# Will this change to a Trainium2 kernel pass its check?

The kernel runs 3 model parts in a row (bitnet, griffin, tinyllama) on the 8 cores of one Trainium2 chip. It is written with Tile and Bass and kept as a source tree under src/, which a build step joins into one file. The check builds it, runs it in the instruction-level simulator with the race detector on, and compares the outputs with a reference. The source before the change passes.

## The change

~~~diff
--- a/src/bitnet/down.py
+++ b/src/bitnet/down.py
@@ -19,7 +19,7 @@
 def run(f, b, w, g):
     nc, ys, zs = f.nc, (b.y0, b.y1, b.y2), (g.z0, g.z1)
     with section(f, "bitnet_down") as s:
-        for piece, far in ((0, 0), (0, 1), (1, 0), (1, 1), (2, 0), (3, 0)):
+        for piece, far in ((0, 0), (1, 0), (2, 0), (3, 0), (0, 1), (1, 1)):
             for j, out in enumerate(outputs(f)):
                 feed(f, b, w, j, out, piece, far)
         ready = [f.pe.up([feed(f, b, w, j, out, piece, 1) for piece in (2, 3)][-1]) for j, out in enumerate(outputs(f))]
--- a/src/griffin/down.py
+++ b/src/griffin/down.py
@@ -12,12 +12,9 @@
         outs = f.banks[0][:, :256], f.banks[4][:, :256]
         weights = (w.wmd0, w.wmd1, w.wmd2, w.wmd3)
         outputs = [(out, weights, i) for i, out in enumerate(outs)]
-        for piece in range(4):
-            for side in (0, 1):
-                if piece == 3 and side:
-                    break
-                for output in outputs:
-                    half(f, output, landed, piece, side, first=piece == side == 0)
+        for piece, side in ((0, 0), (1, 0), (2, 0), (0, 1), (3, 0), (1, 1), (2, 1)):
+            for output in outputs:
+                half(f, output, landed, piece, side, first=piece == side == 0)
         ready = [f.pe.up(half(f, output, landed, 3, 1, last=True)) for output in outputs]
         s.finish(f.pe, f.pe.at, *weights, *flat(landed))
         for i, y in enumerate(ys):
--- a/src/schedule.py
+++ b/src/schedule.py
@@ -55,9 +55,10 @@
         down.clear_repeats(f, w)
         attend.last_softmaxes(f, m)
         f.stream.load("behind_mix1", hidden[4:], behind=[m.mixG1])
-        for h in (2, 3):
-            mix_out.early(f, m, w, h - 2)
-            attend.last_values(f, m, h)
+        attend.last_values(f, m, 2)
+        attend.last_values(f, m, 3)
+        mix_out.early(f, m, w, 0)
+        mix_out.early(f, m, w, 1)
         exchange_heads(wire, mixed[2:], mine[2:])
     f.stream.load("behind_mix3", lower[:1], behind=[m.mixG3])
     lift.turn_own(f, m)
@@ -100,20 +101,20 @@
         exchange(wire, (g.uG0, g.uG1), (g.u0, g.u1), home=[(lambda r: own[r], back.own[:]), (lambda r: shared[r], back.shared[:])])
     warm.wait(f, "u", 8)
     with gather(f, spreads=[g.mG0, g.mG1]) as wire:
-        f.stream.load("behind_u", hidden[1:], behind=g.uG1)
+        f.stream.load("behind_u", hidden[1:3], behind=g.uG1)
         gates.run(f, g, w)
         exchange(wire, (g.mG0, g.mG1), (g.m0, g.m1))
     tiny_prepare.mask(f, e)
     f.ids.read(f.nc.scalar)
-    warm.wait(f, "m", 20)
+    warm.wait(f, "m", 40)
     with gather(f, spreads=[g.zG0, g.zG1, g.stats]) as wire:
-        f.stream.load("behind_m", tiny_loads.keys_values(f, tw), behind=g.mG1)
+        f.stream.load("behind_m", hidden[3:], behind=g.mG1)
         griffin_mix_out.run(f, g, w, (b.y0, b.y1))
         exchange(wire, (g.zG0, g.zG1), (g.zb0, g.zb1), row=(g.stats, g.row))
     warm.wait(f, "z1", 12)
     landings = (g.hidG0, g.hidG1, g.hidG2, g.hidG3)
     with gather(f, spreads=landings) as wire:
-        f.stream.load("behind_z1", griffin_loads.down(f, w) + [k], behind=g.zG1[:1])
+        f.stream.load("behind_z1", [k] + griffin_loads.down(f, w), behind=g.zG1[:1])
         griffin_gate_up.run(f, g, w)
         pieces = [Piece(landing, hid[:]) for landing, hid in zip(landings, (g.hid0, g.hid1, g.hid2, g.hid3))]
         wire.hops(pieces, ((1, 0), (2, 0), (1, 1), (2, 1), (1, 2), (2, 2), (1, 3), (2, 3)))
@@ -123,7 +124,7 @@
     warm.wait(f, "hid2", 6)
     back, own = f.place("griffin_back", griffin_back.PLAN), griffin_back.landing(f)
     with gather(f, spreads=[t.xG, e.stats], home=[own[:]]) as wire:
-        f.stream.load("behind_hid2", tiny_loads.queries(f, tw), behind=g.hidG3)
+        f.stream.load("behind_hid2", tiny_loads.keys_values(f, tw) + tiny_loads.queries(f, tw), behind=g.hidG3)
         griffin_down.run(f, g, w, e)
         griffin_back.turn(f, g, back)
         exchange(wire, (t.xG,), (e.z,), row=(e.stats, e.row), home=[(lambda r: own[r], back.own[:])])
@@ -138,6 +139,7 @@
         tiny_attend.run(f, t)
         wire.send(t.mixG[:], t.mix[:], "R p j b -> S p j R b")
     griffin_back.store(f, own)
+    warm.wait(f, "mix3", 18, bank=5)
     with gather(f, sends=[t.yG[:LAST]]) as wire:
         tiny_mix_out.run(f, t, w)
         wire.send(t.yG[:LAST], t.y[:LAST, :], EACH)
--- a/src/tinyllama/attend.py
+++ b/src/tinyllama/attend.py
@@ -3,6 +3,7 @@
 from src.common.lines import section
 from src.common.softmax import soften
 from src.tinyllama.config import OWN
+OP = mybir.AluOpType
 ROWS = (128, 64)
 def run(f, t):
     with section(f, "tinyllama_attend") as s:
@@ -47,22 +48,38 @@
     s.finish(f.act, b, f.banks[2])
     return a, b
 def mix(f, t, s, turned):
-    nc, out = f.nc, f.banks[0]
+    nc, tiles = f.nc, [(f.banks[0], q) for q in range(4)] + [(f.banks[3], q) for q in range(2)]
     nc.tensor.wait_ge(f.dve.sem, turned[0])
     nc.tensor.wait_ge(f.act.sem, turned[1])
-    for pair in range(12):
+    for first in (0, 4):
         for j in range(6):
-            for b in (0, 1):
-                cols, rows = slice(16 * pair + 8 * b, 16 * pair + 8 * b + 8), slice(64 * b, 64 * b + 64)
-                lhsT, rhs = (t.v[:, 2 * pair + b, 64 * j : 64 * (j + 1)], t.pT[:, j, cols]) if j < 5 else (t.v2[:], t.pTn[:, cols])
-                inst = nc.tensor.matmul(out[rows, cols], lhsT=lhsT, rhs=rhs, start=j == 0, stop=j == 5)
-    n = f.pe.up(inst)
-    s.finish(f.pe, n, t.v, t.v2, t.pT, t.pTn)
-    view = out[:, :192].rearrange("p (q b j h) -> p b h j q", q=12, b=2, h=2)
-    mixed = t.mix[:].rearrange("p j (q b) -> p b j q", b=2)
+            for g in range(first, min(first + 4, 6)):
+                bank, q = tiles[g]
+                rows, sequences = slice(32 * g, 32 * g + 32), slice(4 * g, 4 * g + 4)
+                if j < 5:
+                    lhsT, rhs = t.pT[:, j, rows], t.v[:, sequences, 64 * j : 64 * (j + 1)]
+                else:
+                    lhsT, rhs = t.pTn[:, rows], t.v2[:].unsqueeze(1).broadcast_to([24, 4, 64])
+                out = bank[32 * q : 32 * q + 32, :256].rearrange("p (b e) -> p b e", b=4)
+                inst = nc.tensor.matmul(out, lhsT=lhsT, rhs=rhs, start=j == 0, stop=j == 5)
+        ready = f.pe.up(inst)
+        nc.vector.wait_ge(f.pe.sem, ready)
+        rows, sel = (128, t.sel0) if first == 0 else (64, t.sel1)
+        for k in range(4):
+            part, own = tiles[first][0][:rows, 64 * k : 64 * (k + 1)], t.own[:rows, k : k + 1]
+            if k == 0:
+                n = f.dve.up(nc.vector.tensor_scalar(out=sel[:rows], in0=part, scalar1=own, scalar2=None, op0=OP.mult))
+            else:
+                nc.vector.wait_ge(f.dve.sem, n)
+                n = f.dve.up(nc.vector.scalar_tensor_tensor(out=sel[:rows], in0=part, scalar=own, in1=sel[:rows], op0=OP.mult, op1=OP.add))
+        s.finish(f.dve, n, sel, t.own, tiles[first][0])
+        nc.tensor.wait_ge(f.dve.sem, n)
+        flipped = f.banks[4][:64, 64 * (first // 4) : 64 * (first // 4) + rows // 2].bitcast(t.sel0.dtype)
+        n = f.pe.up(nc.tensor.transpose(flipped, sel[:rows], f.consts.ident[:rows, :rows]))
+    s.finish(f.pe, n, t.v, t.v2, t.pT, t.pTn, t.sel0, t.sel1, f.consts.ident)
+    view = f.banks[4][:64, :96].bitcast(t.sel0.dtype).rearrange("p (b j h) -> p h j b", b=24, h=2)
     nc.scalar.wait_ge(f.pe.sem, n)
-    for bp in (0, 1):
-        for hp in (0, 1):
-            n = f.act.up(nc.scalar.copy(out=mixed[64 * hp : 64 * hp + 64, bp], in_=view[64 * bp : 64 * bp + 64, bp, hp]))
-    s.finish(f.act, n, t.mix, out)
+    for hp in (0, 1):
+        n = f.act.up(nc.scalar.copy(out=t.mix[64 * hp : 64 * hp + 64], in_=view[:, hp]))
+    s.finish(f.act, n, t.mix, f.banks[4])
 
--- a/src/tinyllama/plan.py
+++ b/src/tinyllama/plan.py
@@ -5,6 +5,8 @@
     "z": ("fix", 5792, [128, 2, 48]),
     "mask": ("fix", 5984, [128, 2, 24]),
     "sq": ("last", 19456, [128, 2, 48]),
+    "ramp": ("last", 19776, [128, 4, 4], F32),
+    "own": ("last", 19712, [128, 4], F32),
     "k": ("deep", 0, [128, 24, 320]),
     "v": ("deep", 15360, [128, 24, 320]),
     "kT": ("tail", 0, [128, 12, 640]),
@@ -31,6 +33,8 @@
     "total": ("front", 15264, [128, 2], F32),
     "inv": ("front", 15296, [128, 2], F32),
     "rot": ("front", 15360, [128, 128]),
+    "sel0": ("front", 15616, [128, 64]),
+    "sel1": ("front", 15744, [64, 64]),
 }
 WEIGHTS = {
     "wq0": ("last", 0, [128, 8, 512]),
--- a/src/tinyllama/prepare.py
+++ b/src/tinyllama/prepare.py
@@ -14,7 +14,21 @@
             n = f.pool.up(nc.gpsimd.affine_select(out=view, in_=view, pattern=[[-8, 24]], compare_op=OP.is_ge, fill=FAR, base=base, channel_multiplier=1))
             nc.gpsimd.wait_ge(f.pool.sem, n)
             n = f.pool.up(nc.gpsimd.affine_select(out=view, in_=view, pattern=[[8, 24]], compare_op=OP.is_ge, fill=FAR, base=7 - base, channel_multiplier=-1))
-        s.finish(f.pool, n, t.mask)
+        f.pool.up(nc.gpsimd.memset(t.own[:], 1.0))
+        f.pool.up(nc.gpsimd.memset(t.ramp[:], 1.0))
+        n = f.pool.at
+        for i in range(4):
+            view = t.ramp[:, i, :]
+            nc.gpsimd.wait_ge(f.pool.sem, n)
+            n = f.pool.up(nc.gpsimd.affine_select(out=view, in_=view, pattern=[[-8, 4]], compare_op=OP.is_ge, fill=0.0, base=-32 * i, channel_multiplier=1))
+            nc.gpsimd.wait_ge(f.pool.sem, n)
+            n = f.pool.up(nc.gpsimd.affine_select(out=view, in_=view, pattern=[[8, 4]], compare_op=OP.is_ge, fill=0.0, base=7 + 32 * i, channel_multiplier=-1))
+        nc.gpsimd.wait_ge(f.pool.sem, n)
+        n = f.pool.up(nc.gpsimd.tensor_add(out=t.own[:], in0=t.ramp[:, 0, :], in1=t.ramp[:, 1, :]))
+        for i in (2, 3):
+            nc.gpsimd.wait_ge(f.pool.sem, n)
+            n = f.pool.up(nc.gpsimd.tensor_add(out=t.own[:], in0=t.own[:], in1=t.ramp[:, i, :]))
+        s.finish(f.pool, n, t.mask, t.own, t.ramp)
 def rotation(f, t):
     nc = f.nc
     cos, sin = col(f, "tinyllama_cos"), col(f, "tinyllama_sin")
~~~

## Review

Nothing has been printed so far apart from the change itself, which moves loads, reorders matmuls and rewrites the tinyllama mix. What order of gathers, loads, waits and runs do the griffin and tinyllama parts of src/schedule.py set before the change, and which plan object does tiny_attend.run receive?

~~~text
$ cat -n src/schedule.py | sed -n '106,165p'
106	    tiny_prepare.mask(f, e)
107	    f.ids.read(f.nc.scalar)
108	    warm.wait(f, "m", 20)
109	    with gather(f, spreads=[g.zG0, g.zG1, g.stats]) as wire:
110	        f.stream.load("behind_m", tiny_loads.keys_values(f, tw), behind=g.mG1)
111	        griffin_mix_out.run(f, g, w, (b.y0, b.y1))
112	        exchange(wire, (g.zG0, g.zG1), (g.zb0, g.zb1), row=(g.stats, g.row))
113	    warm.wait(f, "z1", 12)
114	    landings = (g.hidG0, g.hidG1, g.hidG2, g.hidG3)
115	    with gather(f, spreads=landings) as wire:
116	        f.stream.load("behind_z1", griffin_loads.down(f, w) + [k], behind=g.zG1[:1])
117	        griffin_gate_up.run(f, g, w)
118	        pieces = [Piece(landing, hid[:]) for landing, hid in zip(landings, (g.hid0, g.hid1, g.hid2, g.hid3))]
119	        wire.hops(pieces, ((1, 0), (2, 0), (1, 1), (2, 1), (1, 2), (2, 2), (1, 3), (2, 3)))
120	    hand_back.store(f, own, shared)
121	    tiny_prepare.turn_keys(f, e, (0, 1, 2, 3, 4, 5), (1, 2, 3, 5, 6, 7))
122	    tiny_prepare.rotation(f, t)
123	    warm.wait(f, "hid2", 6)
124	    back, own = f.place("griffin_back", griffin_back.PLAN), griffin_back.landing(f)
125	    with gather(f, spreads=[t.xG, e.stats], home=[own[:]]) as wire:
126	        f.stream.load("behind_hid2", tiny_loads.queries(f, tw), behind=g.hidG3)
127	        griffin_down.run(f, g, w, e)
128	        griffin_back.turn(f, g, back)
129	        exchange(wire, (t.xG,), (e.z,), row=(e.stats, e.row), home=[(lambda r: own[r], back.own[:])])
130	    residual.turn(f, g, e)
131	    tiny_prepare.turn_keys(f, e, (6, 7, 8, 9, 10, 11), (5, 6, 7, 5, 6, 7))
132	    return own
133	def tinyllama(f, e, t, w, own):
134	    t = t.__class__({**vars(t), **vars(e)})
135	    f.stream.load("behind_x3", [tiny_loads.past(f, e)[1]] + tiny_loads.out(f, w), behind=t.xG)
136	    qkv.run(f, t, w)
137	    with gather(f, sends=[t.mixG[:]]) as wire:
138	        tiny_attend.run(f, t)
139	        wire.send(t.mixG[:], t.mix[:], "R p j b -> S p j R b")
140	    griffin_back.store(f, own)
141	    with gather(f, sends=[t.yG[:LAST]]) as wire:
142	        tiny_mix_out.run(f, t, w)
143	        wire.send(t.yG[:LAST], t.y[:LAST, :], EACH)
144	    f.nc.sync.dma_start(out=f.outs[2][:, :], in_=t.yG[:LAST].rearrange("p r c -> p (r c)"))
~~~

Line 106 of src/schedule.py gives tiny_prepare.mask the plan e, and the change adds own, ramp, sel0 and sel1 to tinyllama plans. Which dictionary holds each new name, and which entries of src/tinyllama/plan.py share the offsets in the last and front regions?

~~~text
$ cat -n src/tinyllama/plan.py | sed -n '1,60p'
1	from src.common.arena import F32, landing
2	EARLY = {
3	    **landing("stats", "fix", 5408, [4, 48], F32),
4	    "row": ("last", 19648, [1, 48], F32),
5	    "z": ("fix", 5792, [128, 2, 48]),
6	    "mask": ("fix", 5984, [128, 2, 24]),
7	    "sq": ("last", 19456, [128, 2, 48]),
8	    "k": ("deep", 0, [128, 24, 320]),
9	    "v": ("deep", 15360, [128, 24, 320]),
10	    "kT": ("tail", 0, [128, 12, 640]),
11	    "x": ("front", 14176, [64, 256]),
12	}
13	LATE = {
14	    **landing("xG", "front", 0, [128, 4, 2, 48]),
15	    "mixG": ("front", 1536, [128, 4, 8, 24]),
16	    "yG": ("front", 3072, [64, 8, 256]),
17	    "rbc": ("front", 7168, [128, 24], F32),
18	    "qn": ("front", 7264, [128, 4, 24]),
19	    "kvn": ("front", 7456, [128, 24]),
20	    "q": ("front", 7520, [128, 6, 96]),
21	    "k2": ("front", 8672, [128, 24]),
22	    "v2": ("front", 8736, [24, 64]),
23	    "p0": ("front", 8992, [128, 664]),
24	    "p1": ("front", 10336, [128, 664]),
25	    "pT": ("front", 11680, [128, 5, 192]),
26	    "pTn": ("front", 13600, [24, 192]),
27	    "mix": ("front", 13984, [128, 4, 24]),
28	    "y": ("front", 14688, [64, 256]),
29	    "part": ("front", 15200, [128, 8], F32),
30	    "peak": ("front", 15232, [128, 2], F32),
31	    "total": ("front", 15264, [128, 2], F32),
32	    "inv": ("front", 15296, [128, 2], F32),
33	    "rot": ("front", 15360, [128, 128]),
34	}
35	WEIGHTS = {
36	    "wq0": ("last", 0, [128, 8, 512]),
37	    "wq1": ("last", 8192, [128, 8, 512]),
38	    "wkv": ("deep", 30720, [128, 16, 128]),
39	    "wo": ("front", 24576, [128, 16, 256]),
40	}
~~~

EARLY holds row at last 19648 as [1, 48] F32, so 19648 + 48 * 4 = 19840, while the change puts own at last 19712 and ramp at last 19776, both inside that range. How does src/common/arena.py place plan entries, and does it check or order overlaps?

~~~text
$ cat -n src/common/arena.py | sed -n '1,80p'
1	from concourse import mybir
2	BF16, F32 = mybir.dt.bfloat16, mybir.dt.float32
3	BYTES = {BF16: 2, F32: 4}
4	SIZES = {
5	    "fix": 6144,
6	    "stem": 28160,
7	    "front": 32768,
8	    "work": 14336,
9	    "wide": 21120,
10	    "side": 16384,
11	    "pair": 16384,
12	    "deep": 34816,
13	    "tail": 21504,
14	    "last": 21184,
15	}
16	def _starts():
17	    out, at = {}, 0
18	    for zone, size in SIZES.items():
19	        out[zone] = at
20	        at += size
21	    return out, at
22	STARTS, TOTAL = _starts()
23	class Arena:
24	    def __init__(self, nc, stack):
25	        self.nc = nc
26	        self.base = (nc.sbuf_base + 31) // 32 * 32
27	        stack.enter_context(nc.sbuf_tensor("arena", [128, TOTAL + 32], mybir.dt.uint8))
28	        self.banks = [nc.alloc_psum_tensor(f"bank{i}", [128, 512], F32) for i in range(8)]
29	    def place(self, name, zone, at, shape, dtype=BF16):
30	        size = BYTES[dtype]
31	        for n in shape[1:]:
32	            size *= n
33	        assert at % 32 == 0 and at + size <= SIZES[zone], f"{name}: {at} + {size} is past the end of {zone}"
34	        return self.nc.alloc_sbuf_tensor_at(name, list(shape), dtype, offset=self.base + STARTS[zone] + at)
35	    def place_all(self, prefix, table):
36	        return Places({name: self.place(f"{prefix}_{name}", *row) for name, row in table.items()})
37	class Places:
38	    def __init__(self, tensors):
39	        self.__dict__.update(tensors)
40	        for name in [n[:-5] for n in tensors if n.endswith("_near")]:
41	            self.__dict__[name] = (tensors[name + "_near"], tensors[name + "_far"])
42	def landing(name, zone, at, shape, dtype=BF16):
43	    size = BYTES[dtype]
44	    for n in shape[1:]:
45	        size *= n
46	    return {f"{name}_near": (zone, at, shape, dtype), f"{name}_far": (zone, at + size, shape, dtype)}
47	def narrow(bank, cols):
48	    return bank[:, : cols // 2].bitcast(BF16)
~~~

src/common/arena.py line 33 only asserts alignment and the zone's end, so overlapping placements are accepted there. The plan offsets are known, but the writer of tinyllama's row has not been seen. What does src/griffin/down.py do with row and in which order, with its matmul halves?

~~~text
$ cat -n src/griffin/down.py | sed -n '1,60p'
1	from concourse import mybir
2	from src.common.lines import section
3	from src.common.norm import squares_row
4	from src.common.vectors import col
5	from src.griffin.config import TOKENS
6	from src.griffin.feed import flat, half
7	from src.tinyllama.config import TOKENS as NEXT
8	ACT, OP = mybir.ActivationFunctionType, mybir.AluOpType
9	def run(f, g, w, t):
10	    nc, ys, landed = f.nc, (g.yy0, g.yy1), (g.hidG0, g.hidG1, g.hidG2, g.hidG3)
11	    with section(f, "griffin_down") as s:
12	        outs = f.banks[0][:, :256], f.banks[4][:, :256]
13	        weights = (w.wmd0, w.wmd1, w.wmd2, w.wmd3)
14	        outputs = [(out, weights, i) for i, out in enumerate(outs)]
15	        for piece in range(4):
16	            for side in (0, 1):
17	                if piece == 3 and side:
18	                    break
19	                for output in outputs:
20	                    half(f, output, landed, piece, side, first=piece == side == 0)
21	        ready = [f.pe.up(half(f, output, landed, 3, 1, last=True)) for output in outputs]
22	        s.finish(f.pe, f.pe.at, *weights, *flat(landed))
23	        for i, y in enumerate(ys):
24	            nc.vector.wait_ge(f.pe.sem, ready[i])
25	            n = f.dve.up(nc.vector.tensor_tensor(out=y[:], in0=outs[i], in1=g.x1[:, i, :], op=OP.add))
26	            s.finish(f.dve, n, f.banks[4 * i], g.x1, y)
27	            nc.scalar.wait_ge(f.dve.sem, n)
28	            f.act.up(nc.scalar.activation(out=t.z[:, i, :], in_=y[:, TOKENS - NEXT :], func=ACT.Copy, scale=col(f, "tinyllama_g_a", i)))
29	        s.finish(f.act, f.act.at, t.z)
30	        squares_row(f, s, [[(0, t.sq[:, i, :], y[:, TOKENS - NEXT :]) for i, y in enumerate(ys)]], t.row, NEXT, f.banks[5], [t.sq])
31	        s.finish(f.act, f.act.at, *ys, f.vectors.cols)
~~~

row is t.row at griffin/down.py line 30, and its uses are the open side of the overlap. What does the old src/tinyllama/attend.py do with banks 0, 2 and 3, t.pT and t.mix, before the rewritten mix?

~~~text
$ cat -n src/tinyllama/attend.py | sed -n '1,70p'
1	from concourse import mybir
2	from src.common.arena import narrow
3	from src.common.lines import section
4	from src.common.softmax import soften
5	from src.tinyllama.config import OWN
6	ROWS = (128, 64)
7	def run(f, t):
8	    with section(f, "tinyllama_attend") as s:
9	        groups = []
10	        for i, rows in enumerate(ROWS):
11	            wide, rest = f.banks[4 + 2 * i][:rows, :512], f.banks[5 + 2 * i][:rows, :152]
12	            n = score(f, t, i, wide, rest)
13	            p = (t.p0, t.p1)[i]
14	            groups.append((rows, n, [(wide, p[:rows, :512]), (rest, p[:rows, 512:])]))
15	        s.finish(f.pe, f.pe.at, t.q, t.kT, t.k2, t.mask, f.consts.ident)
16	        soft = soften(f, s, groups, t.peak, t.total, t.inv, [t.p0, t.p1, *f.banks[4:8]], t.part)
17	        turned = turn(f, t, s, soft)
18	        mix(f, t, s, turned)
19	def score(f, t, i, wide, rest):
20	    nc, tiles = f.nc, range(ROWS[i] // 32)
21	    for out, slot in ((wide, slice(0, 512)), (rest[:, :128], slice(512, 640)), (rest[:, 128:], None)):
22	        for a in (0, 1):
23	            for q in tiles:
24	                g = 4 * i + q
25	                keys = t.k2[:] if slot is None else t.kT[:, 2 * g + a, slot]
26	                nc.tensor.matmul(out[32 * q : 32 * q + 32], lhsT=t.q[:, g, 32 * a : 32 * a + 32], rhs=keys, start=a == 0, stop=a == 1 and slot is not None)
27	    rows = ROWS[i]
28	    return f.pe.up(nc.tensor.matmul(rest[:, 128:], lhsT=f.consts.ident[:rows, :rows], rhs=t.mask[:rows, i, :], start=False, stop=True))
29	def turn(f, t, s, soft):
30	    nc, eye = f.nc, f.consts.ident
31	    first, second = narrow(f.banks[1], 576).rearrange("p (j r) -> p j r", j=3), narrow(f.banks[2], 576).rearrange("p (j r) -> p j r", j=3)
32	    nc.tensor.wait_ge(f.dve.sem, soft)
33	    for j in range(6):
34	        out, keys = (first, second)[j // 3][:, j % 3, :], 128 if j < 5 else OWN
35	        for p, at, rows in ((t.p0, 0, 128), (t.p1, 128, 64)):
36	            inst = nc.tensor.transpose(out[:keys, at : at + rows], p[:rows, 128 * j : 128 * j + keys], eye[:rows, :rows])
37	        if j == 2:
38	            half = f.pe.up(inst)
39	    n = f.pe.up(inst)
40	    s.finish(f.pe, n, t.p0, t.p1)
41	    nc.vector.wait_ge(f.pe.sem, half)
42	    a = f.dve.up(nc.vector.tensor_copy(out=t.pT[:, 0:3, :], in_=first))
43	    nc.scalar.wait_ge(f.pe.sem, n)
44	    f.act.up(nc.scalar.copy(out=t.pT[:, 3:5, :], in_=second[:, :2, :]))
45	    b = f.act.up(nc.scalar.copy(out=t.pTn[:], in_=second[:OWN, 2, :]))
46	    s.finish(f.dve, a, f.banks[1])
47	    s.finish(f.act, b, f.banks[2])
48	    return a, b
49	def mix(f, t, s, turned):
50	    nc, out = f.nc, f.banks[0]
51	    nc.tensor.wait_ge(f.dve.sem, turned[0])
52	    nc.tensor.wait_ge(f.act.sem, turned[1])
53	    for pair in range(12):
54	        for j in range(6):
55	            for b in (0, 1):
56	                cols, rows = slice(16 * pair + 8 * b, 16 * pair + 8 * b + 8), slice(64 * b, 64 * b + 64)
57	                lhsT, rhs = (t.v[:, 2 * pair + b, 64 * j : 64 * (j + 1)], t.pT[:, j, cols]) if j < 5 else (t.v2[:], t.pTn[:, cols])
58	                inst = nc.tensor.matmul(out[rows, cols], lhsT=lhsT, rhs=rhs, start=j == 0, stop=j == 5)
59	    n = f.pe.up(inst)
60	    s.finish(f.pe, n, t.v, t.v2, t.pT, t.pTn)
61	    view = out[:, :192].rearrange("p (q b j h) -> p b h j q", q=12, b=2, h=2)
62	    mixed = t.mix[:].rearrange("p j (q b) -> p b j q", b=2)
63	    nc.scalar.wait_ge(f.pe.sem, n)
64	    for bp in (0, 1):
65	        for hp in (0, 1):
66	            n = f.act.up(nc.scalar.copy(out=mixed[64 * hp : 64 * hp + 64, bp], in_=view[64 * bp : 64 * bp + 64, bp, hp]))
67	    s.finish(f.act, n, t.mix, out)
~~~

The writer of row is squares_row, which griffin/down.py imports from src/common/norm.py. What does the whole function do, with its bank and its waits?

~~~text
$ cat -n src/common/norm.py | sed -n '1,45p'
1	from concourse import mybir
2	ACT = mybir.ActivationFunctionType
3	def inverse_root(f, out, total, width):
4	    nc, n = f.nc, out.shape[0]
5	    if f.act.at:
6	        nc.scalar.wait_ge(f.act.sem, f.act.at)
7	    at = f.act.up(nc.scalar.activation(out=out, in_=total, func=ACT.Ln, bias=f.consts.eps[:n], scale=1.0 / width))
8	    nc.scalar.wait_ge(f.act.sem, at)
9	    return f.act.up(nc.scalar.activation(out=out, in_=out, func=ACT.Exp, scale=-0.5))
10	def squares_row(f, s, groups, row, width, bank, used):
11	    nc, counts = f.nc, []
12	    for group in groups:
13	        for _, sq, x in group:
14	            counts.append(f.act.up(nc.scalar.activation(out=sq, in_=x, func=ACT.Square)))
15	    for group in groups:
16	        for i, (at, sq, _) in enumerate(group):
17	            nc.tensor.wait_ge(f.act.sem, counts.pop(0))
18	            inst = nc.tensor.matmul(bank[:1, at : at + sq.shape[1]], lhsT=f.consts.ones[:, :1], rhs=sq, start=i == 0, stop=i == len(group) - 1)
19	    n = f.pe.up(inst)
20	    nc.scalar.wait_ge(f.pe.sem, n)
21	    at = f.act.up(nc.scalar.copy(out=row[:1, :width], in_=bank[:1, :width]))
22	    s.finish(f.pe, n, f.consts.ones, *used)
23	    s.finish(f.act, at, row, bank, *used)
24	def spread(f, parts, stats):
25	    nc, steps = f.nc, [(part, rows) for rows in stats for part in parts]
26	    for i, ((out, ones, (at, n)), rows) in enumerate(steps):
27	        inst = nc.tensor.matmul(out, lhsT=ones, rhs=rows[:4, at : at + n], start=i == 0, stop=i == len(steps) - 1)
28	    return f.pe.up(inst)
~~~

norm.py line 21 writes only partition 0 of row, through f.act. Not known is how Tile treats two placed tensors on the same bytes. Which lines of docs speak of unwritten or stale reads, of the same bytes, or of alloc_sbuf_tensor_at?

~~~text
$ grep -rnE 'unwritten|uninitiali[sz]ed|stale|another tensor|same bytes|alloc_sbuf_tensor_at' docs
(library or docs, not printed)
~~~

The grep pointed to docs/trainium-docs/programming-models/02-tile.md lines 154, 160 and 323; it says that tensors which alloc_sbuf_tensor_at puts on common bytes under different names count as aliases, and that, with sections that are given done=, Tile orders accesses to them outside section bodies and at the edges of these. What exactly does Tile order between aliases at the edges of a section?

~~~text
$ cat -n docs/trainium-docs/programming-models/02-tile.md | sed -n '148,172p'
(library or docs, not printed)
~~~

02-tile.md line 154 showed that, for sections given done=, Tile orders aliases at body edges; own and row are placed under different names by alloc_sbuf_tensor_at (arena.py lines 34 and 36) and accessed in different sections, so they likely do not race. Griffin's down order after the change interleaves piece 3 side 0 before sides 1 of pieces 1 and 2, and ends with half(3, 1). What does src/griffin/feed.py half require of order, of start and stop, and of waits on landings?

~~~text
$ cat -n src/griffin/feed.py | sed -n '1,40p'
1	def half(f, output, landed, piece, far, first=False, last=False):
2	    out, weights, chunk = output
3	    for r in range(4):
4	        lhsT = weights[piece][:, 4 * far + r, 128 * chunk : 128 * (chunk + 1)]
5	        inst = f.nc.tensor.matmul(out, lhsT=lhsT, rhs=landed[piece][far][:, r, :], start=first and r == 0, stop=last and r == 3)
6	    return inst
7	def near(f, outputs, landed, let_out=None):
8	    for piece in range(len(landed)):
9	        for i, output in enumerate(outputs):
10	            inst = half(f, output, landed, piece, 0, first=piece == 0)
11	            if let_out and piece == i == 0:
12	                let_out(inst)
13	def far(f, output, landed):
14	    for piece in range(len(landed)):
15	        inst = half(f, output, landed, piece, 1, last=piece == len(landed) - 1)
16	    return f.pe.up(inst)
17	def flat(landed):
18	    return [t for pair in landed for t in pair]
~~~

Griffin's halves are one reorder; the bitnet one changes the piece and far order in src/bitnet/down.py, with first and last matmul flags not seen yet. How does feed set start and stop there, and does it wait per landing?

~~~text
$ cat -n src/bitnet/down.py | sed -n '1,40p'
1	from concourse import mybir
2	from src.bitnet.config import REPEATS
3	from src.bitnet.mix_out import SLOTS, moving
4	from src.common.lines import section
5	from src.common.norm import squares_row
6	from src.common.vectors import col
7	ACT, OP = mybir.ActivationFunctionType, mybir.AluOpType
8	def clear_repeats(f, w):
9	    with section(f, "bitnet_repeats") as s:
10	        s.finish(f.pool, f.pool.up(f.nc.gpsimd.memset(w.wd2[:REPEATS], 0.0)), w.wd2)
11	def outputs(f):
12	    return f.banks[0][:, :320], f.banks[3][:, :320], f.banks[1][:, :160]
13	def feed(f, b, w, j, out, piece, far):
14	    t, landed, count = (w.wd0, w.wd1, w.wd2, w.wd3)[piece], (b.hidG0, b.hidG1, b.hidG2, b.remG)[piece][far], 4 if piece < 3 else 2
15	    for k in range(count):
16	        first, last = piece == far == k == 0, piece == 3 and far == 1 and k == 1
17	        inst = f.nc.tensor.matmul(out, lhsT=t[:, count * far + k, 128 * j : 128 * (j + 1)], rhs=moving(f, landed[:, k, :], j), start=first, stop=last)
18	    return inst
19	def run(f, b, w, g):
20	    nc, ys, zs = f.nc, (b.y0, b.y1, b.y2), (g.z0, g.z1)
21	    with section(f, "bitnet_down") as s:
22	        for piece, far in ((0, 0), (0, 1), (1, 0), (1, 1), (2, 0), (3, 0)):
23	            for j, out in enumerate(outputs(f)):
24	                feed(f, b, w, j, out, piece, far)
25	        ready = [f.pe.up([feed(f, b, w, j, out, piece, 1) for piece in (2, 3)][-1]) for j, out in enumerate(outputs(f))]
26	        s.finish(f.pe, f.pe.at, w.wd0, w.wd1, w.wd2, w.wd3, *b.hidG0, *b.hidG1, *b.hidG2, *b.remG)
27	        for j, (out, (at, n)) in enumerate(zip(outputs(f), SLOTS)):
28	            nc.vector.wait_ge(f.pe.sem, ready[j])
29	            at = f.dve.up(nc.vector.tensor_tensor(out=ys[j][:], in0=out, in1=b.x1[:, at : at + n], op=OP.add))
30	            s.finish(f.dve, at, ys[j], b.x1, f.banks[(0, 3, 1)[j]])
31	            if j < 2:
32	                nc.scalar.wait_ge(f.dve.sem, at)
33	                at = f.act.up(nc.scalar.activation(out=zs[j][:], in_=ys[j][:, :256], func=ACT.Copy, scale=col(f, "griffin_g_a", j)))
34	                s.finish(f.act, at, zs[j])
35	        squares_row(f, s, [[(0, g.sq[:, 0, :], b.y0[:, :256]), (0, g.sq[:, 1, :], b.y1[:, :256])]], g.row, 256, f.banks[2], [g.sq])
36	        s.finish(f.act, f.act.at, b.y0, b.y1, f.vectors.cols)
~~~

feed and half keep first and last flags. The moved calls last_values and early are in src/bitnet/attend.py and src/bitnet/mix_out.py, and the second early call was between the two last_values. Which banks and waits does early use?

~~~text
$ grep -rnE 'def |banks\[|finish|wait_ge|keepalive' src/bitnet/mix_out.py
8:def outputs(f):
9:    return f.banks[0][:, :320], f.banks[1][:, :320], f.banks[4][:, :160]
10:def moving(f, whole, j):
12:def head(f, m, w, h):
20:def early(f, m, w, h):
23:        s.finish(f.pe, f.pe.at, *used, *(f.banks[i] for i in (0, 1, 4)))
24:def last(f, m, b, w):
28:        s.finish(f.pe, f.pe.at, *used)
30:            nc.vector.wait_ge(f.pe.sem, ready[j])
32:            nc.scalar.wait_ge(f.dve.sem, f.dve.at)
34:            s.finish(f.act, n, zs[j])
35:        s.finish(f.dve, f.dve.at, m.xT, b.x1, *(f.banks[i] for i in (0, 1, 4)))
37:        squares_row(f, s, groups, b.row, 480, f.banks[2], [b.sq, b.x1])
38:        s.finish(f.act, f.act.at, f.vectors.cols)
~~~

Attend's last_values carries the other side of the bitnet reorder. Which banks and tensors do they touch?

~~~text
$ cat -n src/bitnet/attend.py | sed -n '32,110p'
32	    nc, p, pT = f.nc, (m.p0, m.p1)[head % 2], (m.pT0, m.pT1)[head % 2]
33	    if soft:
34	        nc.tensor.wait_ge(f.dve.sem, soft)
35	    view = narrow(f.banks[6], 576)
36	    for r, (r0, rn) in enumerate(TILES):
37	        for t in range(r, 3):
38	            t0, n = TILES[t]
39	            at = SPANS[t] + r0
40	            out = view[:rn, TURNED[r] + t0 - r0 : TURNED[r] + t0 - r0 + n]
41	            inst = nc.tensor.transpose(out, p[:n, at : at + rn], f.consts.ident[:n, :n])
42	    n = f.pe.up(inst)
43	    s.finish(f.pe, n, p, f.consts.ident)
44	    nc.scalar.wait_ge(f.pe.sem, n)
45	    f.act.up(nc.scalar.copy(out=pT[:, :512], in_=view[:, :512]))
46	    n = f.act.up(nc.scalar.copy(out=pT[:64, 512:576], in_=view[:64, 512:576]))
47	    s.finish(f.act, n, f.banks[6])
48	    return n
49	def mix(f, m, s, head, turned):
50	    nc, pT, bank, out = f.nc, (m.pT0, m.pT1)[head % 2], f.banks[7], (m.mix0, m.mix1, m.mix2, m.mix3)[head]
51	    nc.tensor.wait_ge(f.act.sem, turned)
52	    for r, (r0, rn) in enumerate(TILES):
53	        span = 320 - r0
54	        inst = nc.tensor.matmul(bank[:, r0:320], lhsT=m.v[:rn, r, :], rhs=pT[:rn, TURNED[r] : TURNED[r] + span], start=r == 0, stop=r == 2)
55	    n = f.pe.up(inst)
56	    s.finish(f.pe, n, pT, m.v)
57	    nc.vector.wait_ge(f.pe.sem, n)
58	    n = f.dve.up(nc.vector.tensor_copy(out=out[:], in_=bank[:, :320]))
59	    s.finish(f.dve, n, out, bank)
60	def bufs(m, head):
61	    return ((m.swap0, m.t10, m.t20, m.q0), (m.swap1, m.t11, m.t21, m.q1))[head % 2]
62	def softmax_of(f, m, head):
63	    p, peak, total, inv = ((m.p0, m.peak0, m.sum0, m.inv0), (m.p1, m.peak1, m.sum1, m.inv1))[head % 2]
64	    groups = [(n, 0, [(r, p[:n, at : at + r.shape[1]])]) for r, at, (_, n) in zip(score_rows(f, head), SPANS, TILES)]
65	    return groups, peak, total, inv, [p, *f.banks[2 * (head % 2) : 2 * (head % 2) + 2]]
66	def first(f, m, w, rides):
67	    with section(f, "bitnet_attend0") as s:
68	        made = turn_tables(f, m, s)
69	        free = rotate(f, m, s, f.banks[3], *bufs(m, 1)[:3], m.k, tables=made, scale=SCALE)
70	        ready = project(f, m, w, s, 0)
71	        f.stream.issue(s, rides)
72	        values(f, m, s)
73	        rotated = rotate(f, m, s, f.banks[4], *bufs(m, 0), ready=ready)
74	        ready = project(f, m, w, s, 1)
75	        score(f, m, s, 0, rotated)
76	        rotate(f, m, s, f.banks[5], *bufs(m, 1), ready=ready, free=free)
77	def step(f, m, w, i):
78	    with section(f, f"bitnet_attend{i}") as s:
79	        ready = project(f, m, w, s, i + 1)
80	        soft = soften(f, s, *softmax_of(f, m, i - 1))
81	        turned = turn(f, m, s, i - 1, soft)
82	        score(f, m, s, i)
83	        rotate(f, m, s, f.banks[4 + (i + 1) % 2], *bufs(m, i + 1), ready=ready)
84	        mix(f, m, s, i - 1, turned)
85	def last_softmaxes(f, m):
86	    with section(f, "bitnet_attend3") as s:
87	        score(f, m, s, 3)
88	        scored = f.pe.at
89	        two, three = softmax_of(f, m, 2), softmax_of(f, m, 3)
90	        ready2 = peaks(f, s, two[0], two[1])
91	        f.nc.vector.wait_ge(f.pe.sem, scored)
92	        ready3 = peaks(f, s, three[0], three[1])
93	        done2 = exps(f, s, two[0], ready2, two[1], two[2], two[4])
94	        done3 = exps(f, s, three[0], ready3, three[1], three[2], three[4])
95	        divide(f, s, two[0], done2, two[2], two[3], two[4])
96	        divide(f, s, three[0], done3, three[2], three[3], three[4])
97	def last_values(f, m, head):
98	    with section(f, f"bitnet_attend_mix{head}") as s:
99	        mix(f, m, s, head, turn(f, m, s, head))
~~~

The last lines showed that last_values uses banks 6 and 7, while early uses 0, 1 and 4. The change's hunk for attend adds reads of t.own in mix, after griffin_down. Whether the check reports own's lost bytes as a bad read or merely as a mismatch was not shown.

## Verdict

1. The change moves loads, reorders matmuls and adds own, ramp, sel0 and sel1.
2. Reorders: bitnet feed (down.py 13-18) keeps start at (0,0) and stop at (3,1); griffin half (feed.py 1-6) likewise. early uses banks 0, 1, 4 (mix_out.py 23); last_values uses 6 and 7 (bitnet/attend.py 35, 50). That closes the reorders for the banks.
3. Mix: bank 4 is reused only after the PE wait on soft (attend.py 32); sel0 starts at 15616, the end of rot (15360 + 128 * 2). soften is unread, so its ordering is only likely.
4. Decisive: row is last 19648 to 19840 (48 * 4 bytes) on partition 0, and own is last 19712 to 19728, inside it on partition 0. arena.py 33 does not refuse that. mask writes own at schedule.py 106; griffin_down at 127 then copies all 48 values into row[:1] (norm.py 21). own and row are aliases, placed under different names by alloc_sbuf_tensor_at, and Tile orders these at the edges of sections given done= (02-tile.md 154), so likely there is no race.
5. attend at 138 then reads own as scalars: partition 0 holds row values 16 to 19 instead of 1, 0, 0, 0. Those bytes are now another tensor's. Whether the simulator names this or only the comparison fails was not shown; bad read likely.

Forecast: bad read.

## The check

~~~text
tile_stack_bitnet_griffin_tinyllama.py: 44 modules, 1765 lines
E   concourse.bass_interp.WorkerFailure: Worker process crashed during simulation: 1 (exit code 1), 2 (exit code 1), 3 (exit code 1), 4 (exit code 1), 5 (exit code 1), 6 (exit code 1), 7 (exit code 1), 8 (exit code 1)
E   Worker 1 raised RuntimeError: Attempt to read data for sbuf tensor timed_kernel/early_own_281 (id: 194) accessed memory that's potentially conflicting with
E     - timed_kernel/early_row_276 (debug: Some(OpDebugInfo(OpDebugInfoData { op_name: None, tensorizer_id: None, filename: Some("tile_stack_bitnet_griffin_tinyllama.py"), lineno: Some(37), bass_funcname: Some("common_arena__Arena.place"), kernel_name: Some("test_tile_stack_bitnet_griffin_tinyllama:timed_kernel"), 
E    [len(self.mem_ids) = 241]
E   caused by RuntimeError: in instruction I-25162: OpDebugInfo(OpDebugInfoData { op_name: None, tensorizer_id: None, filename: Some("tile_stack_bitnet_griffin_tinyllama.py"), lineno: Some(1425), bass_funcname: Some("tinyllama_attend__mix"), kernel_name: Some("test_tile_stack_bitnet_griffin_tinyllama:timed_kernel"), 
E   (The other workers' errors are in this exception's `raised`, and on stderr.)
1 failed
~~~

## Finding the cause

The run answered the open question: the check reports a read of early_own on bytes last written through early_row, raised in tinyllama_attend mix. Where can own go in zone last, and which lines of src/ now name own, ramp or that zone?

~~~text
$ grep -rnE '"last"|"own"|"ramp"|t\.own|t\.ramp' src
src/griffin/plan.py:4:    **landing("stats", "last", 16384, [4, 256], F32),
src/griffin/plan.py:9:    "row": ("last", 18432, [1, 256], F32),
src/griffin/plan.py:44:    "wu": ("last", 0, 2, 256),
src/griffin/plan.py:45:    "wy": ("last", 8192, 2, 256),
src/griffin/hand_back.py:3:PLAN = {"own": ("work", 6912, [128, 2, 256])}
src/griffin/hand_back.py:9:            turn_back(f, s, y[:], 128, f.banks[1 + i], t.own[:, :, 128 * i : 128 * (i + 1)])
src/griffin/hand_back.py:11:        s.finish(f.act, f.act.at, t.own)
src/common/arena.py:14:    "last": 21184,
src/tinyllama/plan.py:4:    "row": ("last", 19648, [1, 48], F32),
src/tinyllama/plan.py:7:    "sq": ("last", 19456, [128, 2, 48]),
src/tinyllama/plan.py:8:    "ramp": ("last", 19776, [128, 4, 4], F32),
src/tinyllama/plan.py:9:    "own": ("last", 19712, [128, 4], F32),
src/tinyllama/plan.py:40:    "wq0": ("last", 0, [128, 8, 512]),
src/tinyllama/plan.py:41:    "wq1": ("last", 8192, [128, 8, 512]),
src/tinyllama/prepare.py:17:        f.pool.up(nc.gpsimd.memset(t.own[:], 1.0))
src/tinyllama/prepare.py:18:        f.pool.up(nc.gpsimd.memset(t.ramp[:], 1.0))
src/tinyllama/prepare.py:21:            view = t.ramp[:, i, :]
src/tinyllama/prepare.py:27:        n = f.pool.up(nc.gpsimd.tensor_add(out=t.own[:], in0=t.ramp[:, 0, :], in1=t.ramp[:, 1, :]))
src/tinyllama/prepare.py:30:            n = f.pool.up(nc.gpsimd.tensor_add(out=t.own[:], in0=t.own[:], in1=t.ramp[:, i, :]))
src/tinyllama/prepare.py:31:        s.finish(f.pool, n, t.mask, t.own, t.ramp)
src/tinyllama/attend.py:69:            part, own = tiles[first][0][:rows, 64 * k : 64 * (k + 1)], t.own[:rows, k : k + 1]
src/tinyllama/attend.py:75:        s.finish(f.dve, n, sel, t.own, tiles[first][0])
src/bitnet/plan.py:42:    **landing("stats", "last", 16384, [4, 480], F32),
src/bitnet/hand_back.py:3:PLAN = {"own": ("tail", 8960, [64, 5, 256]), "shared": ("tail", 11520, [32, 5, 128])}
src/bitnet/hand_back.py:9:        turn_back(f, s, b.y0[:], 64, f.banks[4], t.own[:, :, 0:128])
src/bitnet/hand_back.py:10:        turn_back(f, s, b.y1[:], 64, f.banks[5], t.own[:, :, 128:256])
src/bitnet/hand_back.py:13:        s.finish(f.act, f.act.at, t.own, t.shared)
~~~

The grep gave the users of zone last: its size is 21184, and bitnet's far stats end at 16384 + 2 * 4 * 480 = 20224. No listed entry starts at or above that offset. Does the kernel pass with own at 20224, outside row?

The message says that a read of early_own finds memory potentially conflicting with early_row, in tinyllama_attend mix. In src/tinyllama/plan.py, row fills last 19648 to 19648 + 48 * 4 = 19840 on partition 0, and the change's line 9 puts own at 19712 to 19712 + 4 * 4 = 19728, inside it. tiny_prepare.mask writes own at src/schedule.py line 106 of the old source; griffin_down runs later, at old line 127, and squares_row copies 48 values into row[:1] (src/common/norm.py line 21), over own's partition 0. Then mix reads own[:rows, k : k + 1] as its scalar (src/tinyllama/attend.py lines 69 to 74). The message is not one of the race detector: the bytes are row's by then. The ramp also shares row's bytes on partition 0, but its readers in prepare.py precede the copy.

~~~diff
--- a/src/tinyllama/plan.py
+++ b/src/tinyllama/plan.py
@@ -6,7 +6,7 @@
     "mask": ("fix", 5984, [128, 2, 24]),
     "sq": ("last", 19456, [128, 2, 48]),
     "ramp": ("last", 19776, [128, 4, 4], F32),
-    "own": ("last", 19712, [128, 4], F32),
+    "own": ("last", 20224, [128, 4], F32),
     "k": ("deep", 0, [128, 24, 320]),
     "v": ("deep", 15360, [128, 24, 320]),
     "kT": ("tail", 0, [128, 12, 640]),
~~~

The kernel likely passes: own at last 20224 to 20240 lies past row and past bitnet's far stats, within the zone's 21184 bytes, and no other plan entry listed for the zone covers it, so mix reads the bytes that mask wrote.

~~~text
tile_stack_bitnet_griffin_tinyllama.py: 44 modules, 1765 lines
Relative error of output 0 in the simulator: 6.139e-03
Relative error of output 1 in the simulator: 7.781e-03
Relative error of output 2 in the simulator: 7.729e-03
1 passed
~~~

## Why

In src/tinyllama/plan.py the change put own at last 19712, 16 bytes per partition, inside row, which spans last 19648 to 19840 on partition 0. The mask function in src/tinyllama/prepare.py wrote own; later griffin_down, through squares_row in src/common/norm.py, copied 48 values into row and so over own's partition 0. The mix function in src/tinyllama/attend.py then read own, and the check named early_own against early_row. Moving own alone to 20224 made the kernel pass, which isolates the placement.

Shared bytes alone did not fail here: before the change and in the version that passed, tinyllama's row lay within bitnet's far stats (last 18304 to 20224), whereas own failed because row was written between own's write and its later read.

Read before the verdict: src/schedule.py:106-165, src/tinyllama/plan.py:1-60, src/common/arena.py:1-80, src/griffin/down.py:1-60, src/tinyllama/attend.py:1-70, src/common/norm.py:1-45, docs/trainium-docs/programming-models/02-tile.md:148-172, src/griffin/feed.py:1-40, src/bitnet/down.py:1-40, src/bitnet/attend.py:32-110.
